# Will this change to a Trainium2 kernel pass its check?

The kernel runs 3 model parts in a row (beit, dsv2, gptneo) on the 8 cores of one Trainium2 chip. It is written with Tile and Bass and kept as a source tree under src/, which a build step joins into one file. The check builds it, runs it in the instruction-level simulator with the race detector on, and compares the outputs with a reference. The source before the change passes.

## The change

~~~diff
--- a/src/beit/attention.py
+++ b/src/beit/attention.py
@@ -6,7 +6,7 @@
 from src.common.softmax import attend
 ACT = mybir.ActivationFunctionType
 SCORES = (0, 1, 2, 6)
-def run(nc, arena, c, t, s, at):
+def run(nc, arena, c, t, s, at, more):
     bv = first_column("beit_b_v")
     own = (slice(0, 64), slice(64, 128))
     for n in (NUMBER["beit.hank0"], NUMBER["beit.hank1"]):
@@ -22,6 +22,8 @@
         q = slice(i * 128, (i + 1) * 128)
         if i == 0:
             nc.tensor.wait_ge(s.act, of_v[1])
+        if i == 3:
+            more()
         for r in range(4):
             for h in range(2):
                 mm = nc.tensor.matmul(arena.banks[4][own[h], q], t.v[:, r, own[h]], t.pt[:, h, r, q], start=r == 0, stop=r == 3)
--- a/src/beit/stages.py
+++ b/src/beit/stages.py
@@ -49,29 +49,30 @@
     with tc.tile_critical(name="beit_in", done=done):
         sp = k.load(done, "beit.wo", "beit.wo")
         sp = stream.own(nc, s, done, dsv2_loads.own_tiles(k.d, k.ins, k.on_sp), k.d.wkvo, sp)
-        k.load(done, "beit.bor", "dsv2.wqr", sp)
+        k.load(done, "beit.bor", "dsv2.wg0", sp)
         warm(nc, arena, c, 5, 12)
         at = norm_in.run(nc, arena, c, t, s)
         done.update({(s.dve, at[2] - 1): [c.cols_a[:]], (s.dve, at[2]): [c.cols_b[:]]})
         at = qkv.run(nc, arena, c, t, s, at)
-        at = mix.run(nc, arena, c, t, s, at)
-        settle(done, s, at, [t.x, t.h, t.hT, t.stats, t.aggr, t.small, t.wq, t.wk, t.wv, t.qT, t.kT, t.v, t.p, t.pt, t.mixT, t.hank,
+        at = mix.run(nc, arena, c, t, s, at, lambda: routing.gates(nc, arena, c, k.d, s))
+        settle(done, s, at, [k.d.grow, t.x, t.h, t.hT, t.stats, t.aggr, t.small, t.wq, t.wk, t.wv, t.qT, t.kT, t.v, t.p, t.pt, t.mixT, t.hank,
                              t.gb, c.eye, c.flip, c.ones, c.first, c.rows_a, c.rows_b, c.eps6, *arena.banks])
 def feed_forward(k):
     nc, tc, arena, c, s, t = k.nc, k.tc, k.arena, k.c, k.s, k.b
     land = [t.mixr, *mlp.landing(t), t.yall0, t.yall1, t.yall2, t.yall3, *dsv2.landing(k), k.d.rall, k.d.wkv]
     with tc.collective(replica_groups=EVERY, shared_outs=[x[:] for x in land], sems=15) as cc:
         scatter(cc, 0, t.mixr[:], t.mixT[:], "R p (S c) -> S p R c")
-        dsv2.route(k)
+        dsv2.count(k)
         own_rows(k)
         vectors(k)
         dsv2.columns(k)
+        dsv2.rank(k)
         dsv2.fold_query(k)
         done = {}
         with tc.tile_critical(name="beit_out", done=done):
             stream.behind(nc, t.mixr[:])
             k.load(done, "beit.wup", "beit.wdn")
-            warm(nc, arena, c, 6, 10)
+            warm(nc, arena, c, 6, 3)
             at = out_proj.project(nc, arena, c, t, s)
             warm(nc, arena, c, 6, 12)
             at = out_proj.norm(nc, arena, c, t, s, at)
@@ -88,7 +89,7 @@
         with tc.tile_critical(name="beit_mlp", done=done):
             nc.scalar.preload_act_table_set("gelu_apprx_tanh_and_others")
             stream.behind(nc, t.hall0[:])
-            k.load(done, "dsv2.sg1", "dsv2.wg2")
+            k.load(done, "dsv2.wg1", "dsv2.wg1")
             warm(nc, arena, c, 6, 1)
             at = mlp.up(nc, arena, c, t, s)
             done[(s.pe, at[0])] = [t.wup[:], *[x[:] for x in mlp.landing(t)]]
--- a/src/common/order.py
+++ b/src/common/order.py
@@ -1,10 +1,10 @@
 ORDER = (
     "beit.x0", "beit.x1", "beit.x2", "beit.x3", "beit.wq", "beit.wk", "beit.wv", "beit.hank0", "beit.hank1",
-    "beit.wo", "beit.bor", "beit.lsr", "dsv2.cos", "dsv2.sin", "dsv2.grow", "dsv2.lift", "dsv2.wqr",
+    "beit.wo", "beit.bor", "beit.lsr", "dsv2.cos", "dsv2.sin", "dsv2.grow", "dsv2.lift", "dsv2.wqr", "dsv2.sg1", "dsv2.wg0",
     "beit.wup", "beit.wdn",
-    "dsv2.sg1", "dsv2.wg2",
+    "dsv2.wg1",
     "gptneo.k0", "gptneo.k1", "dsv2.wo", "dsv2.su1",
-    "dsv2.wu1", "dsv2.wg1", "dsv2.wg0", "dsv2.wu0", "dsv2.wu4", "dsv2.wd0", "dsv2.wd1", "dsv2.wd2", "dsv2.wd3",
+    "dsv2.wu0", "dsv2.wu1", "dsv2.wg2", "dsv2.wu2", "dsv2.wd0", "dsv2.wd1", "dsv2.wd2", "dsv2.wd3",
     "gptneo.wq", "gptneo.wk", "gptneo.wv",
     "gptneo.v0", "gptneo.v1", "gptneo.wo",
 )
--- a/src/dsv2/config.py
+++ b/src/dsv2/config.py
@@ -1,6 +1,6 @@
 SCALE = 0.093819419
 HID_TILES = [128] * 6 + [112]
 TILES = 5, 4, 3, 0, 1, 2
-SPLIT = {"g": (("0", 0, 256), ("2", 256, 384), ("1", 384, 704)), "u": (("0", 0, 128), ("4", 128, 384), ("1", 384, 704))}
+SPLIT = {"g": (0, 3, 9, 16), "u": (0, 6, 11, 16)}
 PARTS = slice(0, 256), slice(256, 384)
 
--- a/src/dsv2/experts.py
+++ b/src/dsv2/experts.py
@@ -6,7 +6,7 @@
 ACT = mybir.ActivationFunctionType
 BANKS = {5: (0, 1), 4: (2, 3), 3: (4, 5), 0: (0, 1), 1: (2, 3), 2: (4, 5)}
 TURNED, SPREAD = 6, 7
-NEEDS = {5: ("wg1", "wu1"), 0: ("wg0", "wu0"), 1: ("wu4",), 2: ("wg2",)}
+NEEDS = {0: ("wg0", "wu0"), 3: ("wg1",), 6: ("wu1",), 9: ("wg2",), 11: ("wu2",)}
 def landed(t):
     return t.x0, t.x1, t.x2, t.x3
 def piece(t, a, m):
@@ -42,14 +42,15 @@
         inv_root(nc, self.s, self.h.at["act"], t.rstc[:], out, self.c.eps6[:], 1.0 / 2048)
         self.h.at["act"] += 2
         self.of["root",] = self.s.act, self.h.at["act"]
-    def rows(self, a, m, bank, on_act, free=()):
-        nc, t, tp = self.nc, self.t, self.arena.bank16(bank)
-        x, root = piece(t, a, m), t.rstc[:, a:a + 1]
+    def turn_rows(self, a, m, bank, *free):
+        nc, tp, x = self.nc, self.arena.bank16(bank), piece(self.t, a, m)
         self.wait(nc.tensor, *free)
         for r in range(8):
             last = nc.tensor.transpose(tp[:, r * 128:r * 128 + 128], x[:, r, :], self.c.eye[:])
         self.mark("pe", last, "turned", a, m)
-        dst, src = t.xr[:, a, :, m, :], tp.rearrange("p (r f) -> p r f", r=8)
+    def rows(self, a, m, bank, on_act):
+        nc, t, root = self.nc, self.t, self.t.rstc[:, a:a + 1]
+        dst, src = t.xr[:, a, :, m, :], self.arena.bank16(bank).rearrange("p (r f) -> p r f", r=8)
         engine = nc.scalar if on_act else nc.vector
         self.wait(engine, ("turned", a, m), ("root",))
         if on_act:
@@ -94,7 +95,6 @@
     def products(self, j, n):
         nc, i = self.nc, TILES.index(j)
         if n == 0:
-            arrived(nc.tensor, self.s, *("dsv2." + name for name in NEEDS.get(j, ())))
             self.wait(nc.tensor, *((("hs", x) for x in TILES[:i] if BANKS[x] == BANKS[j]) if i > 2 else [("xs", 14), ("xs", 15)]))
         for k in range(16):
             mm = self.product(j, n, k)
@@ -133,21 +133,25 @@
         for m in range(2):
             for a in range(2):
                 self.shared(a, m)
+        units = list(zip(range(4, 8), ((0, 0), (1, 0), (0, 1), (1, 1))))
+        for bank, (a, m) in units:
+            self.turn_rows(a, m, bank)
         self.roots()
         nc.scalar.preload_act_table_set("silu_and_others")
-        for bank, (a, m) in enumerate(((0, 0), (1, 0), (0, 1), (1, 1))):
-            self.rows(a, m, 4 + bank, bank == 1)
+        for bank, (a, m) in units:
+            self.rows(a, m, bank, bank == 5)
         for a in range(2):
             self.product_shared(a)
         for m in range(2):
-            self.rows(2, m, 4 + m, m == 1, [("xr", m, 0)])
+            self.turn_rows(2, m, 4 + m, ("xr", m, 0))
+            self.rows(2, m, 4 + m, m == 1)
             self.shared(2, m)
-        arrived(nc.tensor, s, *("dsv2." + name for name in NEEDS[5]))
         for k in range(4):
             self.selected(k)
         self.product_shared(2)
         for k in range(16):
             self.wait(nc.tensor, ("xs", k))
+            arrived(nc.tensor, s, *("dsv2." + name for name in NEEDS.get(k, ())))
             if k == 0:
                 self.wait(nc.tensor, *(("hids", a) for a in range(3)), ("root",))
             for j in TILES[0:2]:
--- a/src/dsv2/loads.py
+++ b/src/dsv2/loads.py
@@ -8,8 +8,8 @@
            "dsv2.wo": (t.wo[:], tiles(ins["dsv2_w_o"][:, :]), t.wo)}
     for w, name, a, b in ((t.wg, "g", "dsv2_w_gate", "dsv2_w_sg"), (t.wu, "u", "dsv2_w_up", "dsv2_w_su")):
         expert = tiles(ins[a][0, :, :])
-        for part, first, last in SPLIT[name]:
-            out[f"dsv2.w{name}{part}"] = (w[:, :, first:last], expert[:, :, first:last], w)
+        for part, (first, last) in enumerate(zip(SPLIT[name], SPLIT[name][1:])):
+            out[f"dsv2.w{name}{part}"] = (w[:, first:last, 0:704], expert[:, first:last, :], w)
         out[f"dsv2.s{name}1"] = (w[:, :, 704:880], tiles(ins[b][:, :]), w)
     down, shared = ins["dsv2_w_down"], ins["dsv2_w_sd"]
     out["dsv2.wd0"] = (t.wd[:, 0:5, :], tiles(down[0, 0:640, :]), t.wd)
--- a/src/dsv2/plan.py
+++ b/src/dsv2/plan.py
@@ -25,7 +25,7 @@
     "dsv2.st": ("const", 6528, [128, 384], BF16),
     "dsv2.sel": ("const", 4736, [128, 3, 128], BF16),
     "dsv2.lane": ("up", 0, [128, 1], F32),
-    "dsv2.most": ("up", 32, [128, 1], F32),
+    "dsv2.most": ("up", 32, [128, 4], F32),
     "dsv2.count": ("up", 64, [128, 1], I32),
     "dsv2.some": ("up", 6144, [128, 384], F32),
     "dsv2.rank": ("up", 7680, [128, 384], F32),
--- a/src/dsv2/routing.py
+++ b/src/dsv2/routing.py
@@ -5,23 +5,27 @@
 LEAST = 32
 def constants(nc, t):
     nc.gpsimd.iota(t.lane[:], [[0, 1]], base=1, channel_multiplier=1, allow_small_or_imprecise_dtypes=True)
-def rank(nc, arena, c, t, s):
-    gates = arena.bank(1, 384)
+def gates(nc, arena, c, t, s):
     landed(nc.tensor, s, "dsv2.grow")
-    nc.tensor.matmul(gates, c.ones[0:1, :], t.grow[:], start=True, stop=True).then_inc(s.pe, 1)
-    nc.vector.wait_ge(s.pe, 1)
-    nc.vector.tensor_scalar(t.some[:], gates, 0.0, None, ALU.not_equal).then_inc(s.dve, 1)
-    nc.vector.wait_ge(s.dve, 1)
+    nc.tensor.matmul(arena.bank(1, 384), c.ones[0:1, :], t.grow[:], start=True, stop=True)
+def count(nc, arena, t, s):
+    for a in range(3):
+        tokens = slice(a * 128, a * 128 + 128)
+        nc.vector.tensor_scalar(t.some[:, tokens], arena.bank(1, 384)[:, tokens], 0.0, None, ALU.not_equal, ALU.add,
+                                accum_out=t.most[:, a:a + 1]).then_inc(s.dve, 1)
+    nc.vector.wait_ge(s.dve, 3)
+    nc.vector.tensor_reduce(t.most[:, 3:4], t.most[:, 0:3], mybir.AxisListType.X, ALU.max).then_inc(s.dve, 1)
+    nc.vector.wait_ge(s.dve, 4)
+    nc.vector.tensor_scalar(t.count[:], t.most[:, 3:4], float(LEAST), None, ALU.max).then_inc(s.dve, 1)
+    return 0, 0, 5, 0
+def rank(nc, arena, t, s):
     for a in range(3):
         tile = t.some[:, a * 128:a * 128 + 128]
         nc.vector.tensor_tensor_scan(t.rank[:, a * 128:a * 128 + 128], tile, tile, 0.0, ALU.add, ALU.max).then_inc(s.dve, 1)
-    nc.vector.wait_ge(s.dve, 4)
-    nc.vector.tensor_reduce(t.most[:], t.rank[:, 127:384:128], mybir.AxisListType.X, ALU.max).then_inc(s.dve, 1)
-    nc.vector.wait_ge(s.dve, 5)
-    nc.vector.tensor_scalar(t.count[:], t.most[:], float(LEAST), None, ALU.max).then_inc(s.dve, 1)
+    nc.vector.tensor_copy(t.gates[:], arena.bank(1, 384)).then_inc(s.dve, 1)
+    nc.vector.wait_ge(s.dve, 3)
     nc.vector.scalar_tensor_tensor(t.st[:], t.rank[:], t.lane[:], t.some[:], ALU.is_equal, ALU.mult).then_inc(s.dve, 1)
-    nc.vector.tensor_copy(t.gates[:], gates).then_inc(s.dve, 1)
-    return 1, 0, 8, 0
+    return 0, 0, 5, 0
 def columns(nc, t, s):
     n = nc.tensor.value_load(t.count[0:1, 0:1], min_val=LEAST, max_val=128)
     one, three = nc.tensor.shape_register(0), nc.tensor.shape_register(1)
--- a/src/dsv2/stages.py
+++ b/src/dsv2/stages.py
@@ -70,7 +70,7 @@
     k.tile = out_sums.Rows(nc, arena, t, s, None, 0)
     with tc.tile_critical(name="dsv2_up", done=done):
         stream.behind(nc, t.x0[:])
-        k.load(done, "dsv2.wu1", "gptneo.wv")
+        k.load(done, "dsv2.wu0", "gptneo.wv")
         warm(nc, arena, c, 7, 3)
         of_products = hidden.Experts(nc, arena, c, t, s, h, k.slots).run(k.tile.fill)
         finish(done, of_products, t.wg, t.wu, t.xs)
--- a/src/dsv2/start.py
+++ b/src/dsv2/start.py
@@ -16,11 +16,16 @@
     with k.tc.tile_critical(name="dsv2_fold_q", done=done):
         at = weights.fold_query(k.nc, k.c, t, s)
         settle(done, s, at, [t.half, t.wqr, t.wqc, k.c.cols_b])
-def route(k):
+def count(k):
     s, t, done = k.s, k.d, {}
-    with k.tc.tile_critical(name="dsv2_route", done=done):
-        at = routing.rank(k.nc, k.arena, k.c, t, s)
-        settle(done, s, at, [t.grow, t.some, t.rank, t.most, t.lane, t.count, t.gates, t.st, k.c.ones, k.arena.banks[1]])
+    with k.tc.tile_critical(name="dsv2_count", done=done):
+        at = routing.count(k.nc, k.arena, t, s)
+        settle(done, s, at, [t.some, t.most, t.count, k.arena.banks[1]])
+def rank(k):
+    s, t, done = k.s, k.d, {}
+    with k.tc.tile_critical(name="dsv2_rank", done=done):
+        at = routing.rank(k.nc, k.arena, t, s)
+        settle(done, s, at, [t.some, t.rank, t.lane, t.gates, t.st, k.arena.banks[1]])
 def columns(k):
     s, done = k.s, {}
     with k.tc.tile_critical(name="dsv2_columns", done=done):
~~~

## Review

The change moves the gate broadcast matmul into the attention block, splits dsv2 routing into count and rank, and reorders weight loads. This look asks how src/beit/stages.py builds its critical blocks, which loads each block issues, and which tiles each block lists as done.

~~~text
$ cat -n src/beit/stages.py | sed -n '1,80p'
1	from src.beit import attention as mix
2	from src.beit import finish, loads, mlp, norm_in, out_proj, qkv
3	from src.common import consts, stream
4	from src.common.exchange import EVERY, gather, scatter
5	from src.common.sems import settle
6	from src.common.warm import warm
7	from src.dsv2 import loads as dsv2_loads
8	from src.dsv2 import routing
9	from src.dsv2 import start as dsv2
10	def flat(x):
11	    return x[:].rearrange("p r k c -> p r (k c)")
12	def start(k):
13	    nc, c, s, t, d = k.nc, k.c, k.s, k.b, k.d
14	    nc.scalar.preload_act_table_set("natural_log_exp_and_others")
15	    done = {}
16	    with k.tc.tile_critical(name="loads_in", done=done):
17	        consts.load_first(nc, c, s, k.ins)
18	        k.load(done, "beit.x0", "beit.hank1")
19	        consts.load_columns(nc, c, s, k.ins)
20	        k.on_sp = nc.sync.partition_id()
21	        nc.sync.nop().then_inc(s.sp, 1)
22	        nc.scalar.nop().then_inc(s.act, 1)
23	        done.update({(s.sp, 10): [c.rows_a[:], c.rows_b[:]], (s.act, 1): [c.first[:]]})
24	    with k.tc.tile_critical(name="pid_dve", done={(s.dve, 1): []}):
25	        k.on_dve = nc.vector.partition_id()
26	        nc.vector.nop().then_inc(s.dve, 1)
27	    consts.build(nc, c)
28	    routing.constants(nc, d)
29	    done = {}
30	    with k.tc.tile_critical(name="own", done=done):
31	        out_proj.choose(nc, c, t, s, k.on_dve)
32	        dsv2.choose(k)
33	        done.update({(s.dve, 2): [t.sel[:], c.eye[:]], (s.dve, 4): [d.mine[:]]})
34	def vectors(k):
35	    arena, c, s, t, done = k.arena, k.c, k.s, k.b, {}
36	    with k.tc.tile_critical(name="beit_vec", done=done):
37	        at = out_proj.vectors(k.nc, arena, c, t, s)
38	        settle(done, s, at, [t.lsa, t.lsr, t.bls, c.cols_a, c.ones, arena.banks[3]])
39	def own_rows(k):
40	    nc, s, t, done = k.nc, k.s, k.b, {}
41	    with k.tc.tile_critical(name="beit_own", done=done):
42	        out_proj.own_rows(nc, k.arena, t).then_inc(s.pe, 1)
43	        k.pid = nc.gpsimd.partition_id()
44	        nc.gpsimd.nop().then_inc(s.pool, 1)
45	        done.update({(s.pe, 1): [t.sel[:], t.x[:], k.arena.banks[5][:]], (s.pool, 1): []})
46	def attention(k):
47	    nc, tc, arena, c, s, t = k.nc, k.tc, k.arena, k.c, k.s, k.b
48	    done = {}
49	    with tc.tile_critical(name="beit_in", done=done):
50	        sp = k.load(done, "beit.wo", "beit.wo")
51	        sp = stream.own(nc, s, done, dsv2_loads.own_tiles(k.d, k.ins, k.on_sp), k.d.wkvo, sp)
52	        k.load(done, "beit.bor", "dsv2.wqr", sp)
53	        warm(nc, arena, c, 5, 12)
54	        at = norm_in.run(nc, arena, c, t, s)
55	        done.update({(s.dve, at[2] - 1): [c.cols_a[:]], (s.dve, at[2]): [c.cols_b[:]]})
56	        at = qkv.run(nc, arena, c, t, s, at)
57	        at = mix.run(nc, arena, c, t, s, at)
58	        settle(done, s, at, [t.x, t.h, t.hT, t.stats, t.aggr, t.small, t.wq, t.wk, t.wv, t.qT, t.kT, t.v, t.p, t.pt, t.mixT, t.hank,
59	                             t.gb, c.eye, c.flip, c.ones, c.first, c.rows_a, c.rows_b, c.eps6, *arena.banks])
60	def feed_forward(k):
61	    nc, tc, arena, c, s, t = k.nc, k.tc, k.arena, k.c, k.s, k.b
62	    land = [t.mixr, *mlp.landing(t), t.yall0, t.yall1, t.yall2, t.yall3, *dsv2.landing(k), k.d.rall, k.d.wkv]
63	    with tc.collective(replica_groups=EVERY, shared_outs=[x[:] for x in land], sems=15) as cc:
64	        scatter(cc, 0, t.mixr[:], t.mixT[:], "R p (S c) -> S p R c")
65	        dsv2.route(k)
66	        own_rows(k)
67	        vectors(k)
68	        dsv2.columns(k)
69	        dsv2.fold_query(k)
70	        done = {}
71	        with tc.tile_critical(name="beit_out", done=done):
72	            stream.behind(nc, t.mixr[:])
73	            k.load(done, "beit.wup", "beit.wdn")
74	            warm(nc, arena, c, 6, 10)
75	            at = out_proj.project(nc, arena, c, t, s)
76	            warm(nc, arena, c, 6, 12)
77	            at = out_proj.norm(nc, arena, c, t, s, at)
78	            done.update({(s.act, at[1] - 1): [t.hs0[:]], (s.dve, at[2] - 1): [t.hs1[:]], (s.act, at[1]): [t.hs2[:]], (s.dve, at[2]): [t.hs3[:]]})
79	            at = out_proj.turn_residual(nc, arena, c, t, s, at)
80	            settle(done, s, at, [t.mixr, t.wo, t.lsa, t.bor, t.x1, t.stats, t.aggr, t.small, t.hn, t.x1bT, t.bls, c.eye, c.eye32, c.halves, c.ones,
~~~

The attention block lists every arena bank in settle, and its load at line 52 goes from beit.bor to dsv2.wqr; tiles c.ones and c.eye are in settle too. This look asks how src/beit/attention.py orders the bank 1 users, the tensor queue and the counts around i == 3, where the change inserts the matmul.

~~~text
$ cat -n src/beit/attention.py | sed -n '1,75p'
1	from concourse import mybir
2	from src.beit.qkv import values
3	from src.common.consts import first_column
4	from src.common.order import NUMBER
5	from src.common.sems import RING
6	from src.common.softmax import attend
7	ACT = mybir.ActivationFunctionType
8	SCORES = (0, 1, 2, 6)
9	def run(nc, arena, c, t, s, at):
10	    bv = first_column("beit_b_v")
11	    own = (slice(0, 64), slice(64, 128))
12	    for n in (NUMBER["beit.hank0"], NUMBER["beit.hank1"]):
13	        nc.tensor.wait_ge(s.ring[n % RING], 16 * (n // RING + 1))
14	    def scores(tiles):
15	        for n in tiles:
16	            lo = 384 - 128 * (n // 2)
17	            nc.tensor.matmul(arena.bank(SCORES[n % 4]), c.flip[:], t.hank[:, n % 2, lo:lo + 512], start=True, stop=False)
18	        for n in tiles:
19	            q = slice(n // 2 * 128, n // 2 * 128 + 128)
20	            nc.tensor.matmul(arena.bank(SCORES[n % 4]), t.qT[own[n % 2], q], t.kT[own[n % 2], :], start=False, stop=True).then_inc(s.pe, 1)
21	    def mix(i):
22	        q = slice(i * 128, (i + 1) * 128)
23	        if i == 0:
24	            nc.tensor.wait_ge(s.act, of_v[1])
25	        for r in range(4):
26	            for h in range(2):
27	                mm = nc.tensor.matmul(arena.banks[4][own[h], q], t.v[:, r, own[h]], t.pt[:, h, r, q], start=r == 0, stop=r == 3)
28	        mm.then_inc(s.pe, 1)
29	    def leave(i):
30	        q = slice(i * 128, (i + 1) * 128)
31	        nc.scalar.activation(t.mixT[:, q], arena.bank(4)[:, q], ACT.Identity, bias=c.cols_a[:, bv:bv + 1], scale=1.0).then_inc(s.act, 1)
32	    of_v = []
33	    nc.tensor.wait_ge(s.dve, at[2])
34	    nc.tensor.wait_ge(s.act, at[1])
35	    at, left = attend(nc, arena, c, s, at, [512] * 8, SCORES, 2, scores, t.p, t.small[:, 8:40], (3, 7),
36	                      lambda n: t.pt[:, n % 2, :, n // 2 * 128:n // 2 * 128 + 128], (0, 2, 4, 6),
37	                      {0: (5, (0, 1)), 1: (6, (2, 3)), 2: (7, (4, 5)), 3: (8, (6, 7))}, mix, leave,
38	                      (5, 6), lambda n, pe, act: values(nc, arena, t, s, n, pe, act, of_v))
39	    return at
~~~

Bank 1 serves the scores through SCORES. The load machinery is in src/common/stream.py, which stages.py imports. This look asks how a load is counted on the ring semaphores, what done entry it leaves, and what stream.own and stream.behind wait for.

~~~text
$ cat -n src/common/stream.py | sed -n '1,50p'
1	from src.common.order import NUMBER, ORDER
2	from src.common.sems import RING
3	def issue(nc, s, loads, done, first, last, at=0):
4	    numbers = range(NUMBER[first], NUMBER[last] + 1)
5	    for i, n in enumerate(numbers):
6	        dst, src, tensor = loads[ORDER[n]]
7	        if n >= RING:
8	            nc.sync.wait_ge(s.ring[n % RING], 16 * (n // RING))
9	        nc.sync.dma_start(dst, src).then_inc(s.ring[n % RING], 16)
10	        nc.sync.nop().then_inc(s.sp, 1)
11	        done[(s.sp, at + i + 1)] = [tensor[:]]
12	    return at + len(numbers)
13	def landed(engine, s, *names):
14	    for name in names:
15	        engine.wait_ge(s.ring[NUMBER[name] % RING], 16 * (NUMBER[name] // RING + 1))
16	def behind(nc, x):
17	    nc.sync.keepalive_nop([nc.sync.lower_ap(x)])
18	def own(nc, s, done, pairs, tensor, at):
19	    for dst, src in pairs:
20	        nc.sync.dma_start(dst, src).then_inc(s.own, 16)
21	    nc.sync.nop().then_inc(s.sp, 1)
22	    done[(s.sp, at + 1)] = [tensor[:]]
23	    return at + 1
~~~

The semaphore names and the function settle are in src/common/sems.py. This look asks for the value of RING and for what settle writes when a count in the tuple is zero, since count and rank now return zero for the tensor engine.

~~~text
$ cat -n src/common/sems.py | sed -n '1,40p'
1	RING = 24
2	class Sems:
3	    def __init__(self, tc):
4	        self.pe, self.act, self.dve, self.pool, self.sp = (tc.alloc_semaphore(n) for n in ("pe", "act", "dve", "pool", "sp"))
5	        self.own = tc.alloc_semaphore("own")
6	        self.first = tc.alloc_semaphore("first")
7	        self.cols_a, self.cols_b = tc.alloc_semaphore("cols_a"), tc.alloc_semaphore("cols_b")
8	        self.ring = [tc.alloc_semaphore(f"ring{i}") for i in range(RING)]
9	def settle(done, s, at, tensors):
10	    for sem, value in zip((s.pe, s.act, s.dve, s.pool), at):
11	        if value:
12	            done.setdefault((sem, value), []).extend(x[:] for x in tensors)
~~~

The attention block calls attend with SCORES and the callbacks scores, mix, leave and values. This look asks which banks attend uses at which step in src/common/softmax.py, and whether a bank 1 reader may still be pending when mix(3) starts.

~~~text
$ cat -n src/common/softmax.py | sed -n '1,75p'
1	from concourse import mybir
2	from src.common.pe import turn
3	from src.common.warm import warm
4	ALU = mybir.AluOpType
5	ACT = mybir.ActivationFunctionType
6	AX = mybir.AxisListType
7	def attend(nc, arena, c, s, at, widths, ring, group, scores, p, m, turned, dst, on_act, after, mix, leave, idle=None, fill=None):
8	    pe, act, dve, pool = at
9	    count, ahead = len(widths), len(ring) // group
10	    of_scores, of_exp, evac, left, due = {}, {}, {}, {}, []
11	    def form(g):
12	        tiles = range(g * group, min((g + 1) * group, count))
13	        scores(tiles)
14	        for i, n in enumerate(tiles):
15	            of_scores[n] = pe + i + 1
16	        return len(tiles)
17	    for g in range(ahead):
18	        pe += form(g)
19	    for n in range(-1, count + 1):
20	        if n + 1 < count:
21	            sb, pn, k = arena.bank(ring[(n + 1) % len(ring)], widths[n + 1]), p[:, (n + 1) % 3, 0:widths[n + 1]], 4 * n + 4
22	            nc.vector.wait_ge(s.pe, of_scores[n + 1])
23	            nc.vector.tensor_reduce(m[:, k:k + 1], sb, AX.X, ALU.max, negate=True).then_inc(s.dve, 1)
24	            dve += 1
25	            nc.scalar.wait_ge(s.dve, dve)
26	            nc.scalar.activation(pn, sb, ACT.Exp, bias=m[:, k:k + 1], scale=1.0, accum_out=m[:, k + 1:k + 2]).then_inc(s.act, 1)
27	            act += 1
28	            of_exp[n + 1] = act
29	        if 0 <= n < count:
30	            pn, k, w = p[:, n % 3, 0:widths[n]], 4 * n, widths[n]
31	            nc.vector.wait_ge(s.act, of_exp[n])
32	            nc.vector.reciprocal(m[:, k + 2:k + 3], m[:, k + 1:k + 2]).then_inc(s.dve, 1)
33	            nc.vector.wait_ge(s.dve, dve + 1)
34	            nc.vector.tensor_scalar(pn, pn, m[:, k + 2:k + 3], None, ALU.mult).then_inc(s.dve, 1)
35	            dve += 2
36	            nc.tensor.wait_ge(s.dve, dve)
37	            if n >= 2:
38	                nc.tensor.wait_ge(*evac[n - 2])
39	            tp = arena.bank16(turned[n % 2])
40	            turn(nc, tp, (pn[:, r * 128:(r + 1) * 128] for r in range(w // 128)), c.eye).then_inc(s.pe, 1)
41	            pe += 1
42	            of_turn = pe
43	            if (n + 1) % group == 0 and n + 1 + (ahead - 1) * group < count:
44	                pe += form((n + 1) // group + ahead - 1)
45	            if fill is not None:
46	                pe, act = fill(n, pe, act)
47	            if idle is not None and n >= idle[1]:
48	                warm(nc, arena, c, idle[0], 1)
49	        for h, ready in due:
50	            nc.scalar.wait_ge(s.pe, ready)
51	            leave(h)
52	            act += 1
53	            left[h] = act
54	        due = []
55	        if n >= 1:
56	            w = widths[n - 1]
57	            src = arena.bank16(turned[(n - 1) % 2])[:, 0:w].rearrange("p (r t) -> p r t", t=128)
58	            if n - 1 in on_act:
59	                nc.scalar.wait_ge(s.pe, before_turn)
60	                nc.scalar.copy(dst(n - 1), src).then_inc(s.act, 1)
61	                act += 1
62	                evac[n - 1] = (s.act, act)
63	            else:
64	                nc.vector.wait_ge(s.pe, before_turn)
65	                nc.vector.tensor_copy(dst(n - 1), src).then_inc(s.dve, 1)
66	                dve += 1
67	                evac[n - 1] = (s.dve, dve)
68	        if n >= 0:
69	            before_turn = of_turn
70	        for h, (last, tiles) in after.items():
71	            if n == last:
72	                for i in tiles:
73	                    nc.tensor.wait_ge(*evac[i])
74	                if h - 1 in left:
75	                    nc.tensor.wait_ge(s.act, left[h - 1])
~~~

The lines showed that attend forms scores in groups of two, that PE waits for the DVE count behind each exponential before each turn, and that RING is 24. The change moves routing.rank after the columns step and leaves only part of the work in count. This look asks which tiles columns in src/dsv2/routing.py reads, and whether any of them is written by rank rather than by count.

~~~text
$ cat -n src/dsv2/routing.py | sed -n '1,70p'
1	from concourse import mybir
2	from src.common.pe import turn
3	from src.common.stream import landed
4	ALU = mybir.AluOpType
5	LEAST = 32
6	def constants(nc, t):
7	    nc.gpsimd.iota(t.lane[:], [[0, 1]], base=1, channel_multiplier=1, allow_small_or_imprecise_dtypes=True)
8	def rank(nc, arena, c, t, s):
9	    gates = arena.bank(1, 384)
10	    landed(nc.tensor, s, "dsv2.grow")
11	    nc.tensor.matmul(gates, c.ones[0:1, :], t.grow[:], start=True, stop=True).then_inc(s.pe, 1)
12	    nc.vector.wait_ge(s.pe, 1)
13	    nc.vector.tensor_scalar(t.some[:], gates, 0.0, None, ALU.not_equal).then_inc(s.dve, 1)
14	    nc.vector.wait_ge(s.dve, 1)
15	    for a in range(3):
16	        tile = t.some[:, a * 128:a * 128 + 128]
17	        nc.vector.tensor_tensor_scan(t.rank[:, a * 128:a * 128 + 128], tile, tile, 0.0, ALU.add, ALU.max).then_inc(s.dve, 1)
18	    nc.vector.wait_ge(s.dve, 4)
19	    nc.vector.tensor_reduce(t.most[:], t.rank[:, 127:384:128], mybir.AxisListType.X, ALU.max).then_inc(s.dve, 1)
20	    nc.vector.wait_ge(s.dve, 5)
21	    nc.vector.tensor_scalar(t.count[:], t.most[:], float(LEAST), None, ALU.max).then_inc(s.dve, 1)
22	    nc.vector.scalar_tensor_tensor(t.st[:], t.rank[:], t.lane[:], t.some[:], ALU.is_equal, ALU.mult).then_inc(s.dve, 1)
23	    nc.vector.tensor_copy(t.gates[:], gates).then_inc(s.dve, 1)
24	    return 1, 0, 8, 0
25	def columns(nc, t, s):
26	    n = nc.tensor.value_load(t.count[0:1, 0:1], min_val=LEAST, max_val=128)
27	    one, three = nc.tensor.shape_register(0), nc.tensor.shape_register(1)
28	    nc.tensor.move_shape([one, three], [[(1, n)], [(1, n), (128, 3)]])
29	    nc.tensor.nop().then_inc(s.pe, 1)
30	    return one, three
31	def select(nc, arena, c, t, s, at):
32	    pe, act, dve, pool = at
33	    tp = arena.bank16(1)
34	    turn(nc, tp, (t.st[:, a * 128:a * 128 + 128] for a in range(3)), c.eye).then_inc(s.pe, 1)
35	    nc.vector.wait_ge(s.pe, pe + 1)
36	    nc.vector.tensor_copy(t.sel[:].rearrange("p a n -> p (a n)"), tp[:, 0:384]).then_inc(s.dve, 1)
37	    return pe + 1, act, dve + 1, pool
~~~

The expert weights are consumed in the file src/dsv2/experts.py of the change, with turn_rows added and NEEDS altered. This look asks how selected orders the tensor queue against marks and banks in the unchanged text.

~~~text
$ cat -n src/dsv2/experts.py | sed -n '1,80p'
1	from concourse import mybir
2	from src.common.norms import inv_root
3	from src.common.stream import landed as arrived
4	from src.dsv2.config import PARTS, TILES
5	ALU = mybir.AluOpType
6	ACT = mybir.ActivationFunctionType
7	BANKS = {5: (0, 1), 4: (2, 3), 3: (4, 5), 0: (0, 1), 1: (2, 3), 2: (4, 5)}
8	TURNED, SPREAD = 6, 7
9	NEEDS = {5: ("wg1", "wu1"), 0: ("wg0", "wu0"), 1: ("wu4",), 2: ("wg2",)}
10	def landed(t):
11	    return t.x0, t.x1, t.x2, t.x3
12	def piece(t, a, m):
13	    part = a // 2
14	    at = a * 128 - PARTS[part].start
15	    return landed(t)[2 * part + m][:, :, at:at + 128]
16	class Experts:
17	    def __init__(self, nc, arena, c, t, s, h, shapes):
18	        self.nc, self.arena, self.c, self.t, self.s, self.h = nc, arena, c, t, s, h
19	        self.one, self.three = shapes
20	        self.of = {}
21	    def mark(self, engine, inst, *key):
22	        self.of[key] = self.h.mark(engine, inst)
23	    def wait(self, engine, *keys):
24	        for key in keys:
25	            if key in self.of:
26	                engine.wait_ge(*self.of[key])
27	    def shared(self, a, m):
28	        nc, t = self.nc, self.t
29	        x = piece(t, a, m)
30	        for r in range(8):
31	            for n, w in enumerate((t.wg, t.wu)):
32	                mm = nc.tensor.matmul(self.arena.banks[a][:, n * 176:n * 176 + 176], x[:, r, :], w[:, 2 * r + m, 704:880],
33	                                      start=r == m == n == 0, stop=r == 7 and m == n == 1)
34	        if m:
35	            self.mark("pe", mm, "shared", a)
36	    def roots(self):
37	        nc, t, out = self.nc, self.t, self.arena.bank(3, 3)
38	        for a in range(3):
39	            mm = nc.tensor.matmul(out[:, a:a + 1], t.ssall[:, a * 128:a * 128 + 128], self.c.ones32[0:8, 0:1], start=True, stop=True)
40	        self.mark("pe", mm, "ss")
41	        self.wait(nc.scalar, ("ss",))
42	        inv_root(nc, self.s, self.h.at["act"], t.rstc[:], out, self.c.eps6[:], 1.0 / 2048)
43	        self.h.at["act"] += 2
44	        self.of["root",] = self.s.act, self.h.at["act"]
45	    def rows(self, a, m, bank, on_act, free=()):
46	        nc, t, tp = self.nc, self.t, self.arena.bank16(bank)
47	        x, root = piece(t, a, m), t.rstc[:, a:a + 1]
48	        self.wait(nc.tensor, *free)
49	        for r in range(8):
50	            last = nc.tensor.transpose(tp[:, r * 128:r * 128 + 128], x[:, r, :], self.c.eye[:])
51	        self.mark("pe", last, "turned", a, m)
52	        dst, src = t.xr[:, a, :, m, :], tp.rearrange("p (r f) -> p r f", r=8)
53	        engine = nc.scalar if on_act else nc.vector
54	        self.wait(engine, ("turned", a, m), ("root",))
55	        if on_act:
56	            self.mark("act", nc.scalar.activation(dst, src, ACT.Copy, scale=root), "xr", a, m)
57	        else:
58	            self.mark("dve", nc.vector.tensor_scalar(dst, src, root, None, ALU.mult), "xr", a, m)
59	    def product_shared(self, a):
60	        nc, t, bank, root = self.nc, self.t, self.arena.banks[a], self.t.rstc[:, a:a + 1]
61	        self.wait(nc.scalar, ("shared", a), ("root",))
62	        self.mark("act", nc.scalar.activation(t.sils[:, a, :], bank[:, 0:176], ACT.Silu, scale=root), "sils", a)
63	        self.wait(nc.vector, ("sils", a))
64	        self.mark("dve", nc.vector.scalar_tensor_tensor(t.hids[:, a, :], bank[:, 176:352], root, t.sils[:, a, :], ALU.mult, ALU.mult), "hids", a)
65	    def turn_shared(self):
66	        nc, t, tp = self.nc, self.t, self.arena.bank16(SPREAD)
67	        self.wait(nc.tensor, *(("hids", a) for a in range(3)), ("xs", 15))
68	        for a in range(3):
69	            nc.tensor.transpose(tp[64:128, 512 + a * 128:640 + a * 128], t.hids[:, a, 0:64], self.c.eye[:])
70	        for a in range(3):
71	            last = nc.tensor.transpose(tp[0:112, a * 128:a * 128 + 128], t.hids[:, a, 64:176], self.c.eye[:])
72	        self.mark("pe", last, "turned shared")
73	        self.wait(nc.vector, ("turned shared",))
74	        self.mark("dve", nc.vector.tensor_copy(t.hid[64:128, 5, :], tp[64:128, 512:896]), "five")
75	        self.mark("dve", nc.vector.tensor_copy(t.hid6[0:112, :], tp[0:112, 0:384]), "spread")
76	    def selected(self, k):
77	        nc, t, bank = self.nc, self.t, self.arena.banks[4 + k % 4]
78	        self.wait(nc.tensor, *((("xr", a, m) for a in range(3) for m in range(2)) if k == 0 else [("xs", k - 4)]))
79	        for a in range(3):
80	            mm = nc.tensor.matmul(bank[:, a * 128:a * 128 + 128].shape_from_register(self.one), t.xr[:, a, k // 2, k % 2, :],
~~~

This look asks in what order product_shared, rows, shared and the k loop stand in the method run, and which banks and marks they use.

~~~text
$ cat -n src/dsv2/experts.py | sed -n '81,160p'
81	                                  t.sel[:, a, :].shape_from_register(self.one), start=True, stop=True)
82	        self.mark("pe", mm, "selected", k)
83	        dst, src = t.xs[:, k, :, :].rearrange("p a n -> p (a n)"), bank[:, 0:384]
84	        if k % 2:
85	            self.wait(nc.scalar, ("selected", k))
86	            self.mark("act", nc.scalar.copy(dst, src), "xs", k)
87	        else:
88	            self.wait(nc.vector, ("selected", k))
89	            self.mark("dve", nc.vector.tensor_copy(dst, src), "xs", k)
90	    def product(self, j, n, k):
91	        t, out = self.t, self.arena.bank(BANKS[j][n], 384).rearrange("p (a n) -> p a n", a=3)
92	        return self.nc.tensor.matmul(out.shape_from_register(self.three), (t.wg, t.wu)[n][:, k, j * 128:j * 128 + 128],
93	                                     t.xs[:, k, :, :].shape_from_register(self.three), start=k == 0, stop=k == 15)
94	    def products(self, j, n):
95	        nc, i = self.nc, TILES.index(j)
96	        if n == 0:
97	            arrived(nc.tensor, self.s, *("dsv2." + name for name in NEEDS.get(j, ())))
98	            self.wait(nc.tensor, *((("hs", x) for x in TILES[:i] if BANKS[x] == BANKS[j]) if i > 2 else [("xs", 14), ("xs", 15)]))
99	        for k in range(16):
100	            mm = self.product(j, n, k)
101	        self.mark("pe", mm, "product", j, n)
102	    def hidden(self, j):
103	        nc, t, i = self.nc, self.t, TILES.index(j)
104	        n, (gate, up) = 64 if j == 5 else 128, (self.arena.bank(bank, 384) for bank in BANKS[j])
105	        sil, hs = t.sil[0:n, i % 2, :], t.hs[0:n, i % 2, :]
106	        before = TILES[i - 2] if i > 1 else None
107	        self.wait(nc.scalar, ("product", j, 0), ("hs", before))
108	        self.mark("act", nc.scalar.activation(sil, gate[0:n, :], ACT.Silu), "sil", j)
109	        self.wait(nc.vector, ("product", j, 1), ("sil", j), ("turned", before))
110	        self.mark("dve", nc.vector.tensor_tensor(hs, up[0:n, :], sil, ALU.mult), "hs", j)
111	    def turn(self, j):
112	        nc, t, i, tp = self.nc, self.t, TILES.index(j), self.arena.bank16(TURNED)
113	        n = 64 if j == 5 else 128
114	        before, last = TILES[i - 2] if i > 1 else None, TILES[i - 1] if i else None
115	        self.wait(nc.tensor, ("hs", j), ("hT", last), ("xs", 14))
116	        for a in range(3):
117	            mm = nc.tensor.transpose(tp[:, a * 128:a * 128 + n], t.hs[0:n, i % 2, a * 128:a * 128 + 128], self.c.eye[0:n, 0:n])
118	        self.mark("pe", mm, "turned", j)
119	        self.wait(nc.scalar, ("turned", j), ("spread", before))
120	        self.mark("act", nc.scalar.copy(t.hT[:, i % 2, :, 0:n], tp[:, 0:384].rearrange("p (a f) -> p a f", a=3)[:, :, 0:n]), "hT", j)
121	    def spread(self, j):
122	        nc, t, i, out = self.nc, self.t, TILES.index(j), self.arena.bank(SPREAD, 384)
123	        n = 64 if j == 5 else 128
124	        self.wait(nc.tensor, ("hT", j), ("hid", TILES[i - 1]) if i else ("spread",))
125	        for a in range(3):
126	            mm = nc.tensor.matmul(out[0:n, a * 128:a * 128 + 128], t.hT[:, i % 2, a, 0:n], t.st[:, a * 128:a * 128 + 128], start=True, stop=True)
127	        self.mark("pe", mm, "spread", j)
128	        self.wait(nc.vector, ("spread", j))
129	        self.mark("dve", nc.vector.tensor_tensor(t.hid[0:n, j, :], out[0:n, :], t.gates[0:n, :], ALU.mult), "hid", j)
130	    def run(self, fill):
131	        nc, s = self.nc, self.s
132	        arrived(nc.tensor, s, "dsv2.sg1", "dsv2.su1")
133	        for m in range(2):
134	            for a in range(2):
135	                self.shared(a, m)
136	        self.roots()
137	        nc.scalar.preload_act_table_set("silu_and_others")
138	        for bank, (a, m) in enumerate(((0, 0), (1, 0), (0, 1), (1, 1))):
139	            self.rows(a, m, 4 + bank, bank == 1)
140	        for a in range(2):
141	            self.product_shared(a)
142	        for m in range(2):
143	            self.rows(2, m, 4 + m, m == 1, [("xr", m, 0)])
144	            self.shared(2, m)
145	        arrived(nc.tensor, s, *("dsv2." + name for name in NEEDS[5]))
146	        for k in range(4):
147	            self.selected(k)
148	        self.product_shared(2)
149	        for k in range(16):
150	            self.wait(nc.tensor, ("xs", k))
151	            if k == 0:
152	                self.wait(nc.tensor, *(("hids", a) for a in range(3)), ("root",))
153	            for j in TILES[0:2]:
154	                for n in range(2):
155	                    mm = self.product(j, n, k)
156	            if k < 12:
157	                self.selected(k + 4)
158	        last = self.h.mark("pe", mm)
159	        for j in TILES[0:2]:
160	            self.of["product", j, 0] = self.of["product", j, 1] = last
~~~

PE waits for the exponentials of bank 1 before mix(3). The listing of softmax.py ended at line 75, before the mix callback is called. This look asks what follows the evac waits, whether anything writes a bank after mix(3), and what counts attend returns to settle.

~~~text
$ cat -n src/common/softmax.py | sed -n '70,95p'
70	        for h, (last, tiles) in after.items():
71	            if n == last:
72	                for i in tiles:
73	                    nc.tensor.wait_ge(*evac[i])
74	                if h - 1 in left:
75	                    nc.tensor.wait_ge(s.act, left[h - 1])
76	                mix(h)
77	                pe += 1
78	                due.append((h, pe))
79	    for h, ready in due:
80	        nc.scalar.wait_ge(s.pe, ready)
81	        leave(h)
82	        act += 1
83	        left[h] = act
84	    return (pe, act, dve, pool), left
~~~

Bank 1 must now hold the gate row from the attention block until dsv2_rank, across own_rows, vectors and columns. This look asks which banks choose, own_rows, vectors and project in src/beit/out_proj.py write.

~~~text
$ cat -n src/beit/out_proj.py | sed -n '1,70p'
1	import concourse.bass as bass
2	from concourse import mybir
3	from src.beit.config import TILES
4	from src.common.consts import first_column
5	from src.common.norms import inv_root
6	from src.common.order import NUMBER
7	from src.common.pe import accumulate, turn
8	from src.common.sems import RING
9	from src.common.warm import warm
10	ALU = mybir.AluOpType
11	ACT = mybir.ActivationFunctionType
12	def spread(nc, arena, c, bank, row, stop=True):
13	    for n in range(2):
14	        mm = nc.tensor.matmul(arena.banks[bank][64 * n:64 * n + 64, :], c.ones[0:1, 0:64], row[:, n * 512:(n + 1) * 512], start=True, stop=stop)
15	    return mm
16	def choose(nc, c, t, s, pid):
17	    nc.vector.memset(t.sel[:], 0.0).then_inc(s.dve, 1)
18	    nc.vector.wait_ge(s.dve, 1)
19	    nc.vector.tensor_copy(t.sel[:, bass.ds(pid // 2, 1), :], c.eye[:, bass.ds(pid % 2 * 64, 64)].unsqueeze(1)).then_inc(s.dve, 1)
20	def own_rows(nc, arena, t):
21	    for n in range(2):
22	        mm = accumulate(nc, arena.banks[5][64 * n:64 * n + 64, :], ((t.sel[:, i, :], t.x[:, i, n * 512:(n + 1) * 512]) for i in range(4)))
23	    return mm
24	def vectors(nc, arena, c, t, s):
25	    bd, ls = first_column("beit_b_down"), first_column("beit_ls_m")
26	    for load in (NUMBER["beit.bor"], NUMBER["beit.lsr"]):
27	        nc.tensor.wait_ge(s.ring[load % RING], 16 * (load // RING + 1))
28	    spread(nc, arena, c, 3, t.lsr).then_inc(s.pe, 1)
29	    nc.vector.tensor_tensor(t.bls[:], c.cols_a[:, bd:bd + 8], c.cols_a[:, ls:ls + 8], ALU.mult).then_inc(s.dve, 1)
30	    nc.scalar.wait_ge(s.pe, 1)
31	    nc.scalar.copy(t.lsa[:], arena.bank(3)).then_inc(s.act, 1)
32	    return 1, 1, 1, 0
33	def project(nc, arena, c, t, s):
34	    load = NUMBER["beit.wo"]
35	    nc.tensor.wait_ge(s.ring[load % RING], 16 * (load // RING + 1))
36	    spread(nc, arena, c, 4, t.bor, stop=False)
37	    for k in range(8):
38	        for n in range(2):
39	            mm = nc.tensor.matmul(arena.banks[4][64 * n:64 * n + 64, :], t.mixr[:, k, :], t.wo[:, k, n * 512:(n + 1) * 512],
40	                                  start=False, stop=k == 7)
41	        if k in (0, 7):
42	            mm.then_inc(s.pe, 1)
43	    nc.vector.wait_ge(s.pe, 2)
44	    nc.vector.tensor_tensor(t.x1[:], arena.bank(4), t.lsa[:], ALU.mult).then_inc(s.dve, 1)
45	    nc.vector.wait_ge(s.dve, 1)
46	    nc.vector.tensor_tensor(t.x1[:], t.x1[:], arena.bank(5), ALU.add).then_inc(s.dve, 1)
47	    nc.vector.wait_ge(s.dve, 2)
48	    nc.vector.bn_stats(t.stats[:, 0, 0, :], t.x1[:]).then_inc(s.dve, 1)
49	    nc.vector.wait_ge(s.dve, 3)
50	    nc.vector.bn_aggr(t.aggr[:, 0, :], t.stats[:, 0, 0, :]).then_inc(s.dve, 1)
51	    return 2, 0, 4, 0
52	def norm(nc, arena, c, t, s, at):
53	    pe, act, dve, pool = at
54	    g, b = first_column("beit_g_m"), first_column("beit_b_m")
55	    both, gap, var = arena.bank(2, 2), t.small[:, 0:1], t.small[:, 1:2]
56	    nc.tensor.wait_ge(s.dve, dve)
57	    nc.tensor.matmul(both, c.halves[:], t.aggr[:, 0, :], start=True, stop=True).then_inc(s.pe, 1)
58	    warm(nc, arena, c, 6, 5)
59	    nc.vector.wait_ge(s.pe, pe + 1)
60	    nc.vector.tensor_tensor(gap, t.aggr[:, 0, 0:1], both[:, 0:1], ALU.subtract).then_inc(s.dve, 1)
61	    nc.vector.wait_ge(s.dve, dve + 1)
62	    nc.vector.scalar_tensor_tensor(var, gap, gap, both[:, 1:2], ALU.mult, ALU.add).then_inc(s.dve, 1)
63	    nc.scalar.wait_ge(s.dve, dve + 2)
64	    inv_root(nc, s, act, var, var, c.eps6[:])
65	    nc.vector.wait_ge(s.act, act + 2)
66	    nc.vector.tensor_scalar(t.hn[:], t.x1[:], both[:, 0:1], var, ALU.subtract, ALU.mult).then_inc(s.dve, 1)
67	    nc.tensor.wait_ge(s.dve, dve + 3)
68	    for p in range(2):
69	        turn(nc, arena.bank16((7, 3)[p]), (t.hn[:, k * 128:(k + 1) * 128] for k in (2 * p, 2 * p + 1)), c.eye).then_inc(s.pe, 1)
70	    for p, hs in enumerate((t.hs0, t.hs1, t.hs2, t.hs3)):
~~~

Still open are the source views of the split weights; src/dsv2/loads.py of the change is the place of the expert views. This look asks whether tiles puts the 128-row tile index on axis 1, so that slicing first:last there matches wg[:, first:last, 0:704].

~~~text
$ cat -n src/dsv2/loads.py | sed -n '1,34p'
1	import concourse.bass as bass
2	from src.dsv2.config import SPLIT
3	def tiles(ap):
4	    return ap.rearrange("(k p) n -> p k n", p=128)
5	def loads(t, ins):
6	    out = {"dsv2.wqr": (t.wqr[:], tiles(ins["dsv2_w_q"][:, :]), t.wqr),
7	           "dsv2.lift": (t.lift[:], tiles(ins["dsv2_w_lift"][:, :]), t.lift),
8	           "dsv2.wo": (t.wo[:], tiles(ins["dsv2_w_o"][:, :]), t.wo)}
9	    for w, name, a, b in ((t.wg, "g", "dsv2_w_gate", "dsv2_w_sg"), (t.wu, "u", "dsv2_w_up", "dsv2_w_su")):
10	        expert = tiles(ins[a][0, :, :])
11	        for part, first, last in SPLIT[name]:
12	            out[f"dsv2.w{name}{part}"] = (w[:, :, first:last], expert[:, :, first:last], w)
13	        out[f"dsv2.s{name}1"] = (w[:, :, 704:880], tiles(ins[b][:, :]), w)
14	    down, shared = ins["dsv2_w_down"], ins["dsv2_w_sd"]
15	    out["dsv2.wd0"] = (t.wd[:, 0:5, :], tiles(down[0, 0:640, :]), t.wd)
16	    out["dsv2.wd1"] = (t.wd[0:64, 5, :], down[0, 640:704, :], t.wd)
17	    out["dsv2.wd2"] = (t.wd[64:128, 5, :], shared[0:64, :], t.wd)
18	    out["dsv2.wd3"] = (t.wd[0:112, 6, :], shared[64:176, :], t.wd)
19	    for n, name in enumerate(("cos", "sin")):
20	        out["dsv2." + name] = (t.cst[:, n, :], ins["dsv2_" + name][:, :].rearrange("(p i) c -> p (i c)", i=3), t.cst)
21	    out["dsv2.grow"] = (t.grow[:], ins["dsv2_gates"][:, 0].unsqueeze(0), t.grow)
22	    return out
23	def own_tiles(t, ins, pid):
24	    for n in range(2):
25	        yield t.wkvo[:, n, :], ins["dsv2_w_kv"][bass.ds(pid * 128 + 1024 * n, 128), :]
~~~

loads.py lines 3 and 4 showed that tiles puts the tile index on axis 1, so the new slices match. How op1 works with accum_out in tensor_scalar stays open.

## Verdict

1. Gate matmul on bank 1: attention.py lines 8 and 17 use it for scores 1 and 5. softmax.py lines 31 to 36 make PE wait for DVE behind exponential 5; mix(3) comes at n = 8. Settle covers it, since mix(3) increments PE afterwards.
2. Bank 1 until rank: own_rows uses bank 5, vectors bank 3 (out_proj.py lines 22 and 28), columns no bank. The new settle lists keep bank 1.
3. count increments 3 + 1 + 1 = 5, rank 3 + 1 + 1 = 5, as returned. columns reads count; rank supplies st and gates later.
4. Ring: new numbers 24 to 29 fall on rings 0 to 5; stream.py lines 8 and 15 derive counts from NUMBER. Printed waiters use the same formula.
5. Row splits: waits at k = 0, 3, 6, 9, 11 equal the new boundaries; loads.py line 4 puts the tile index on axis 1. Later products follow all waits.
6. turn_rows: banks 4 to 7, roots bank 3, shared banks 0 to 2; reuse still waits for xr.
7. Open, and weighing most: op1 as the accum_out reduction; no line read states it. It likely sums, giving the same maximum count.

Forecast: passes.

## The check

~~~text
tile_stack_beit_dsv2_gptneo.py: 48 modules, 2087 lines
Relative error of output 0 in the simulator: 3.510e-03
Relative error of output 1 in the simulator: 5.961e-03
Relative error of output 2 in the simulator: 6.558e-03
1 passed
~~~

## What the pass rests on

The check passed, so the reduction by accum_out, left open before, gave acceptable values. In gates itself one explicit wait stands in front of the moved matmul, for the load of dsv2.grow. This run asks whether the attention block is safe without that wait, or whether another order covers the read.

The line landed(nc.tensor, s, "dsv2.grow") in gates of src/dsv2/routing.py makes PE wait for ring semaphore 14 at 16 before the matmul reads t.grow. The load is issued by SP in the same section, beit_in, where Tile adds no waits between instructions, and the s.sp count marks issue, not arrival. The other PE waits on ring semaphores that were read in that section concern loads numbered 8 or less. Without the line the write of t.grow by the DMA and its read by PE should be unordered, likely a data race.

~~~diff
--- a/src/dsv2/routing.py
+++ b/src/dsv2/routing.py
@@ -6,7 +6,6 @@
 def constants(nc, t):
     nc.gpsimd.iota(t.lane[:], [[0, 1]], base=1, channel_multiplier=1, allow_small_or_imprecise_dtypes=True)
 def gates(nc, arena, c, t, s):
-    landed(nc.tensor, s, "dsv2.grow")
     nc.tensor.matmul(arena.bank(1, 384), c.ones[0:1, :], t.grow[:], start=True, stop=True)
 def count(nc, arena, t, s):
     for a in range(3):
~~~

The build should succeed and the run should likely end with the race detector's RaceCondition on tensor dsv2.grow, between the DMA write started by SP and the PE matmul in gates that reads it.

~~~text
tile_stack_beit_dsv2_gptneo.py: 48 modules, 2086 lines
E   concourse.bass_interp.WorkerRaceCondition: Worker process crashed during simulation: 1 (exit code 1), 2 (exit code 1), 3 (exit code 1), 4 (exit code 1), 5 (exit code 1), 6 (exit code 1), 7 (exit code 1), 8 (exit code 1)
E   Worker 1 raised bass_rust.RaceCondition: Single-core race (core 0)
E   READ(timed_kernel/dsv2.grow_184) without proper synchronization with prior op WRITE(timed_kernel/dsv2.grow_184) that updates ring14 to 16, but this READ only waited on ring14 >= 0. The prior op is SDMA packets on HWDGE queue of SP (qSPDynamicHW) engines 0 (#30 on engine 0).
E   Prior Instruction I-396 :  SP DMACopy out=[dt.bfloat16@timed_kernel/dsv2.grow_184_set:[[384, 1], [1, 384]]] in=[dt.bfloat16@dsv2_gates_set:[[384, 1], [1, 384]]] queue=qSPDynamicHW mode=Copy oob_is_err=True cce_op=AluOpType.bypass single_packet=False ant_dge_precooked=True  update:S[ring14]+=16 layer=timed_kernel
E   Current Instruction I-800 :  PE Matmult wait:S[act]>=33 out=[dt.float32@bank1_set:[[512, 128], [1, 384]]] in=[dt.bfloat16@timed_kernel/dsv2.grow_184_set:[[384, 1], [1, 384]], dt.bfloat16@timed_kernel/const.ones_96_set:[[128, 1], [1, 128]]] start_tensor_calc=True stop_tensor_calc=True tile_size=(32, 128) tile_position=(0, 0)  layer=timed_kernel
E   Prior WRITE AP: PhysicalAccessPattern(ap=[[384, 1], [1, 384]], offset=0, dtype=dt.bfloat16, dynamic_ap_info=None, memref='timed_kernel/dsv2.grow_184', memsetref='timed_kernel/dsv2.grow_184_set', shape_register=None, bass_ap=None)
E   Current READ AP: PhysicalAccessPattern(ap=[[384, 1], [1, 384]], offset=0, dtype=dt.bfloat16, dynamic_ap_info=None, memref='timed_kernel/dsv2.grow_184', memsetref='timed_kernel/dsv2.grow_184_set', shape_register=None, bass_ap=None)
E   Shadow view of prior WRITE:273
E   Shadow view of current READ:273
E   Prior Instruction Traceback:
E     File "test_sim_stack_beit_dsv2_gptneo.py", line 1161, in test_tile_stack_beit_dsv2_gptneo
E       _rtest()
E     File "test_sim_stack_beit_dsv2_gptneo.py", line 867, in test_tile_stack_beit_dsv2_gptneo
E       _ret = tile_stack_beit_dsv2_gptneo_kernel(tc, ins, outs)
E     File "src/main.py:6, in tile_stack_beit_dsv2_gptneo_kernel
E       schedule__run(tc, ins, outs)
E     File "src/schedule.py:32, in schedule__run
E       beit_stages__attention(k)
E     File "src/beit/stages.py:52, in beit_stages__attention
E       k.load(done, "beit.bor", "dsv2.wg0", sp)
E     File "src/schedule.py:24, in load
E       return common_stream__issue(self.nc, self.s, self.loads, done, first, last, at)
E     File "src/common/stream.py:9, in common_stream__issue
E       nc.sync.dma_start(dst, src).then_inc(s.ring[n % common_sems__RING], 16)
E   Current Instruction Traceback:
E     File "test_sim_stack_beit_dsv2_gptneo.py", line 1161, in test_tile_stack_beit_dsv2_gptneo
E       _rtest()
E     File "test_sim_stack_beit_dsv2_gptneo.py", line 867, in test_tile_stack_beit_dsv2_gptneo
E       _ret = tile_stack_beit_dsv2_gptneo_kernel(tc, ins, outs)
E     File "src/main.py:6, in tile_stack_beit_dsv2_gptneo_kernel
E       schedule__run(tc, ins, outs)
E     File "src/schedule.py:32, in schedule__run
E       beit_stages__attention(k)
E     File "src/beit/stages.py:57, in beit_stages__attention
E       at = beit_attention__run(nc, arena, c, t, s, at, lambda: dsv2_routing__gates(nc, arena, c, k.d, s))
E     File "src/beit/attention.py:37, in beit_attention__run
E       at, left = common_softmax__attend(nc, arena, c, s, at, [512] * 8, beit_attention__SCORES, 2, scores, t.p, t.small[:, 8:40], (3, 7),
E     File "src/common/softmax.py:76, in common_softmax__attend
E       mix(h)
E     File "src/beit/attention.py:26, in mix
...
E     File "src/dsv2/routing.py:9, in dsv2_routing__gates
E       nc.tensor.matmul(arena.bank(1, 384), c.ones[0:1, :], t.grow[:], start=True, stop=True)
E   caused by RuntimeError: in instruction I-800: OpDebugInfo(OpDebugInfoData { op_name: None, tensorizer_id: None, filename: Some("tile_stack_beit_dsv2_gptneo.py"), lineno: Some(744), bass_funcname: Some("dsv2_routing__gates"), kernel_name: Some("test_tile_stack_beit_dsv2_gptneo:timed_kernel"), 
E   (The other workers' errors are in this exception's `raised`, and on stderr.)
1 failed
~~~

## Why

In the changed kernel, gates in src/dsv2/routing.py runs its PE matmul in the section beit_in, where SP also issues the load of dsv2.grow. The line landed(nc.tensor, s, "dsv2.grow") makes PE wait for ring14 at 16 before the matmul reads that tile. With this line alone removed, the check ended in RaceCondition: the read of dsv2.grow had waited on ring14 >= 0 only, against the DMA write that updates ring14 to 16. The runs do not isolate the use of bank 1, the row-split weight waits, the split into count and rank, turn_rows, or the accum_out reduction; the passing run shows them only together. The kernel passed before and after the move with the ring14 wait ahead of the gate matmul, and failed after the move with that wait taken away.

Read before the verdict: src/beit/stages.py:1-80, src/beit/attention.py:1-75, src/common/stream.py:1-50, src/common/sems.py:1-40, src/common/softmax.py:1-75, src/dsv2/routing.py:1-70, src/dsv2/experts.py:1-80, src/dsv2/experts.py:81-160, src/common/softmax.py:70-95, src/beit/out_proj.py:1-70, src/dsv2/loads.py:1-34.
